# Will this change to a Trainium2 kernel pass its check?

The kernel runs 4 model parts in a row (deberta, vae, musicgen, opt350) on the 8 cores of one Trainium2 chip. It is written with Tile and Bass and kept as a source tree under src/, which a build step joins into one file. The check builds it, runs it in the instruction-level simulator with the race detector on, and compares the outputs with a reference. The source before the change passes.

## The change

~~~diff
--- /dev/null
+++ b/src/common/pipeline.py
@@ -0,0 +1,21 @@
+from src.common.counters import Counter, done
+class Group:
+    def __init__(self, products, evacuate, engine):
+        self.products, self.evacuate, self.engine = products, evacuate, engine
+def run(env, name, groups, banks, tiles):
+    nc, made = env.nc, Counter(env.tc, name + "_made")
+    engines = list({id(g.engine): g.engine for g in groups}.values())
+    out = {id(e): Counter(env.tc, f"{name}_out{i}") for i, e in enumerate(engines)}
+    freed, keys = [], {}
+    with env.tc.tile_critical(name=name, done=keys):
+        for i, g in enumerate(groups):
+            ps = banks[i % len(banks)]
+            if i >= len(banks):
+                counter, n = freed[i - len(banks)]
+                counter.wait(nc.tensor, n)
+            made.mark(g.products(ps))
+            made.wait(g.engine, i + 1)
+            counter = out[id(g.engine)]
+            freed.append((counter, counter.mark(g.evacuate(ps))))
+        keys.update(done([made, *out.values()], [*banks, *tiles]))
+
--- a/src/deberta/mlp.py
+++ b/src/deberta/mlp.py
@@ -1,5 +1,7 @@
 from src.common.env import ACT, BF
 from src.common.norms import RowStats, gained_transpose, normalize_halves
+from src.common.pipeline import Group
+from src.common.pipeline import run as pipeline
 from src.deberta.config import D, EPS, KD, KF
 HALVES = (slice(0, 384), slice(384, 768))
 PER = 4
@@ -17,7 +19,7 @@
             for i, (lhs, rhs, col) in enumerate(mine):
                 out = ps[:, :384] if col is None else ps[:, col - at.start : col - at.start + 128]
                 nc.tensor.matmul(out, lhsT=lhs, rhs=rhs if col is not None else rhs[:, at], start=False, stop=i == len(mine) - 1)
-                if i % 6 == 5:
+                if i % 6 == 2:
                     fill(1)
             self.z.append(ps[:, :384])
             self.stats.add(h, ps[:, :384])
@@ -32,15 +34,23 @@
         self.x1t = self.buf("x1T")
         gained_transpose(self.env, self.t, 128, KD, self.cols["g_a"], self.cols["b_a"], self.x1t)
     def up(self):
-        nc = self.env.nc
-        self.hid = self.buf("hid")
-        for f0 in range(0, KF, PER):
-            ps = self.env.banks("m")
-            for i, f in enumerate(range(f0, f0 + PER)):
-                for k in range(KD):
-                    nc.tensor.matmul(ps[:, i * 128 : (i + 1) * 128], lhsT=self.w["up"][:, k, 128 * f : 128 * (f + 1)], rhs=self.x1t[:, k, :], start=k == 0, stop=k == KD - 1)
-            for i, f in enumerate(range(f0, f0 + PER)):
-                nc.scalar.activation(out=self.hid[:, f, :], in_=ps[:, i * 128 : (i + 1) * 128], func=ACT.Gelu_apprx_tanh, bias=self.cols["b_up"][:, f : f + 1], scale=1.0)
+        env, w, nc = self.env, self.w["up"], self.env.nc
+        self.hid, bias, x = self.buf("hid"), self.cols["b_up"], self.x1t
+        def products(f0):
+            def emit(ps):
+                for i in range(PER):
+                    for k in range(KD):
+                        last = nc.tensor.matmul(ps[:, i * 128 : (i + 1) * 128], lhsT=w[:, k, 128 * (f0 + i) : 128 * (f0 + i + 1)], rhs=x[:, k, :], start=k == 0, stop=k == KD - 1)
+                return last
+            return emit
+        def gelus(f0):
+            def emit(ps):
+                for i in range(PER):
+                    last = nc.scalar.activation(out=self.hid[:, f0 + i, :], in_=ps[:, i * 128 : (i + 1) * 128], func=ACT.Gelu_apprx_tanh, bias=bias[:, f0 + i : f0 + i + 1], scale=1.0)
+                return last
+            return emit
+        groups = [Group(products(f), gelus(f), nc.scalar) for f in range(0, KF, PER)]
+        pipeline(env, "up", groups, [env.banks("m") for _ in range(4)], [w, x, self.hid, self.cols.t])
     def down(self, fill):
         terms = [(self.x1t[:, k, :], self.env.consts.ident[:], 128 * k) for k in range(KD)]
         terms += [(self.hid[:, k, :], self.w["down"][:, k, :], None) for k in range(KF)]
--- a/src/musicgen/layer.py
+++ b/src/musicgen/layer.py
@@ -2,6 +2,8 @@
 from src.common.exchange import Exchange, Spread
 from src.common.heads import causal_mask, two_heads
 from src.common.norms import RowStats, gained_transpose, normalize, normalize_halves
+from src.common.pipeline import Group
+from src.common.pipeline import run as pipeline
 from src.common.products import columns_product, rows_product, sum_parts, transposed
 from src.common.weave import ANY
 from src.musicgen.config import D, DM, EPS, KD, KF, KM, MASKED, OWN_D, SCALE, T
@@ -96,11 +98,18 @@
         self.hid, sums = self.buf("hid"), env.banks("g")
         for n in range(KD):
             nc.tensor.matmul(sums[:, NEXT * n : NEXT * (n + 1)], lhsT=self.y[:, 128 * n : 128 * (n + 1)], rhs=self.pick[:], start=n == 0, stop=False)
-        for f0 in (0, 2):
-            ps = env.banks("m")
-            for f in (f0, f0 + 1):
-                columns_product(env, self.w["up"], ht, KD, T, slice(128 * f, 128 * (f + 1)), ps[:, T * (f - f0) : T * (f - f0 + 1)])
-            nc.scalar.activation(out=self.hid[:, f0 : f0 + 2, :].rearrange("p f t -> p (f t)"), in_=ps[:, : 2 * T], func=ACT.Gelu_apprx_tanh)
+        def products(f0):
+            def emit(ps):
+                for f in (f0, f0 + 1):
+                    for k in range(KD):
+                        last = nc.tensor.matmul(ps[:, T * (f - f0) : T * (f - f0 + 1)], lhsT=self.w["up"][:, k, 128 * f : 128 * (f + 1)], rhs=ht[:, k, :], start=k == 0, stop=k == KD - 1)
+                return last
+            return emit
+        def gelu(f0):
+            out = self.hid[:, f0 : f0 + 2, :].rearrange("p f t -> p (f t)")
+            return lambda ps: nc.scalar.activation(out=out, in_=ps[:, : 2 * T], func=ACT.Gelu_apprx_tanh)
+        groups = [Group(products(f), gelu(f), nc.scalar) for f in range(0, KF, 2)]
+        pipeline(env, "m_up", groups, [env.banks("m"), env.banks("m")], [self.w["up"], ht, self.hid])
         nc.scalar.preload_act_table(ACT.Exp)
         for n in range(KD):
             for f in range(KF):
~~~

## Review

The diff imports Counter and done from src.common.counters and uses tile_critical with done=keys. Where are these defined and which other files in src use Counter, done( and tile_critical?

~~~text
$ grep -rnE 'Counter|done\(|done=|tile_critical|counters' src
src/deberta/attention.py:2:from src.common.counters import Counter, done
src/deberta/attention.py:17:        self.c = {n: Counter(env.tc, f"att_{n}") for n in ("wide", "narrow", "half", "min", "exp", "early", "late", "copied", "lcopied", "product", "div", "inv", "store")}
src/deberta/attention.py:107:        with self.env.tc.tile_critical(name="attention", done=keys):
src/deberta/attention.py:134:            keys.update(done(self.c.values(), self.tiles + [batches[-1].send], early))
src/common/stream.py:13:        with env.tc.tile_critical(name=f"load{self.count}", done={(sem, 16 * len(copies)): list(tiles)}):
src/common/counters.py:1:class Counter:
src/common/counters.py:12:def done(counters, tiles, early=()):
src/common/counters.py:13:    out = {(c.sem, c.n): list(tiles) for c in counters}
~~~

The grep showed Counter and done in src/common/counters.py and two other critical sections, in src/deberta/attention.py and src/common/stream.py. What do mark, wait and done do, and at which count does done release the tiles?

~~~text
$ cat -n src/common/counters.py | sed -n '1,30p'
1	class Counter:
2	    def __init__(self, tc, name):
3	        self.sem, self.n, self.seen = tc.alloc_semaphore(name), 0, {}
4	    def mark(self, inst):
5	        inst.then_inc(self.sem, 1)
6	        self.n += 1
7	        return self.n
8	    def wait(self, engine, n):
9	        if n > self.seen.get(id(engine), 0):
10	            self.seen[id(engine)] = n
11	            engine.wait_ge(self.sem, n)
12	def done(counters, tiles, early=()):
13	    out = {(c.sem, c.n): list(tiles) for c in counters}
14	    for c, n, some in early:
15	        out[(c.sem, n)] = out.get((c.sem, n), []) + list(some)
16	    return out
~~~

Lines 4-16 showed one increment per marked instruction, one wait per engine and higher count, and tiles keyed to each final count. The diff moves up in src/deberta/mlp.py into such a section: what do up, down and the fill calls around it use?

~~~text
$ cat -n src/deberta/mlp.py | sed -n '1,70p'
1	from src.common.env import ACT, BF
2	from src.common.norms import RowStats, gained_transpose, normalize_halves
3	from src.deberta.config import D, EPS, KD, KF
4	HALVES = (slice(0, 384), slice(384, 768))
5	PER = 4
6	class Main:
7	    def __init__(self, env, w, cols, vectors):
8	        self.env, self.w, self.cols, self.vectors = env, w, cols, vectors
9	        self.buf = lambda name: env.arena("dm_" + name)
10	    def _product(self, terms, bias, fill=lambda n: None):
11	        nc, one = self.env.nc, self.env.consts.row
12	        self.z, self.stats = [], RowStats(self.env, 128, 2)
13	        for h, at in enumerate(HALVES):
14	            ps = self.env.banks("a")
15	            nc.tensor.matmul(ps[:, :384], lhsT=one[0:1, :], rhs=self.vectors[0:1, bias, at], start=True, stop=False)
16	            mine = [t for t in terms if t[2] is None or at.start <= t[2] < at.stop]
17	            for i, (lhs, rhs, col) in enumerate(mine):
18	                out = ps[:, :384] if col is None else ps[:, col - at.start : col - at.start + 128]
19	                nc.tensor.matmul(out, lhsT=lhs, rhs=rhs if col is not None else rhs[:, at], start=False, stop=i == len(mine) - 1)
20	                if i % 6 == 5:
21	                    fill(1)
22	            self.z.append(ps[:, :384])
23	            self.stats.add(h, ps[:, :384])
24	    def _normalize(self):
25	        mean, rs = self.stats.finish(EPS)
26	        self.t = self.buf("t")
27	        normalize_halves(self.env, self.z, mean, rs, [self.t[:, at] for at in HALVES])
28	    def attention_output(self, mix, x):
29	        terms = [(self.env.consts.ident[:], x[:], None), *((mix[:, r, :], self.w["wo"][:, r, :], None) for r in range(8))]
30	        self._product(terms, 0)
31	        self._normalize()
32	        self.x1t = self.buf("x1T")
33	        gained_transpose(self.env, self.t, 128, KD, self.cols["g_a"], self.cols["b_a"], self.x1t)
34	    def up(self):
35	        nc = self.env.nc
36	        self.hid = self.buf("hid")
37	        for f0 in range(0, KF, PER):
38	            ps = self.env.banks("m")
39	            for i, f in enumerate(range(f0, f0 + PER)):
40	                for k in range(KD):
41	                    nc.tensor.matmul(ps[:, i * 128 : (i + 1) * 128], lhsT=self.w["up"][:, k, 128 * f : 128 * (f + 1)], rhs=self.x1t[:, k, :], start=k == 0, stop=k == KD - 1)
42	            for i, f in enumerate(range(f0, f0 + PER)):
43	                nc.scalar.activation(out=self.hid[:, f, :], in_=ps[:, i * 128 : (i + 1) * 128], func=ACT.Gelu_apprx_tanh, bias=self.cols["b_up"][:, f : f + 1], scale=1.0)
44	    def down(self, fill):
45	        terms = [(self.x1t[:, k, :], self.env.consts.ident[:], 128 * k) for k in range(KD)]
46	        terms += [(self.hid[:, k, :], self.w["down"][:, k, :], None) for k in range(KF)]
47	        self._product(terms, 1, fill)
48	        self._normalize()
49	    def result(self, out, ready):
50	        env, nc = self.env, self.env.nc
51	        gained_transpose(env, self.t[:, 128 * ready :], 128, KD - ready, self.cols["g_m"][:, ready:], self.cols["b_m"][:, ready:], out[:, ready:])
52	        ps = env.banks("t", BF, D)
53	        for k in range(KD):
54	            nc.tensor.transpose(ps[:, 128 * k : 128 * (k + 1)], out[:, k, :], env.consts.ident[:])
55	        self.y = self.buf("y")
56	        nc.scalar.copy(out=self.y[:], in_=ps[:])
~~~

Counter in src/common/counters.py takes tc.alloc_semaphore, and the diff takes four tiles from env.banks("m") in src/deberta/mlp.py. Where in src are banks, the buf tiles, semaphores and cols.t set up, and with how many slots?

~~~text
$ grep -rnE 'banks|alloc_semaphore|def buf|self\.t\b|tile_pool|arena|Arena|def fill|\.up\(|fill=' src
src/opt350/layer.py:13:        self.w, self.buf = self.weights.w, lambda n: env.arena(f"o_{n}")
src/opt350/layer.py:32:        nc, ps = self.env.nc, self.env.banks("a")
src/opt350/layer.py:39:        first, ps = ps is None, self.env.banks("a") if ps is None else ps
src/opt350/layer.py:77:        ps = env.banks("t", BF, D)
src/opt350/plan.py:1:from src.common.arena import Buf
src/opt350/attention.py:6:    kt = env.arena("o_kT")
src/opt350/attention.py:8:        ps = env.banks("t", BF, 8 * S)
src/opt350/attention.py:15:    unfold, ramp, heads = (env.arena(n)[:BH] for n in ("o_unfold", "o_ramp", "o_heads"))
src/opt350/attention.py:17:    nc.gpsimd.affine_select(out=unfold[:], in_=unfold[:], pattern=[[-2, B]], compare_op=ALU.is_ge, fill=0.0, base=0, channel_multiplier=1)
src/opt350/attention.py:18:    nc.gpsimd.affine_select(out=unfold[:], in_=unfold[:], pattern=[[2, B]], compare_op=ALU.is_ge, fill=0.0, base=1, channel_multiplier=-1)
src/opt350/attention.py:27:    nc, consts, new = env.nc, env.consts, env.arena
src/opt350/attention.py:29:    ps = env.banks("m")
src/opt350/attention.py:36:    s = env.banks("a")
src/opt350/attention.py:48:    tp = env.banks("a")
src/opt350/attention.py:52:    o = env.banks("m")
src/opt350/attention.py:57:    pl = env.banks("a")
src/opt350/weights.py:10:        t, src = self.env.arena(f"o_{name[0]}p"), self.ins[name]
src/opt350/weights.py:24:        self.rows = self.env.arena("o_rows")
src/deberta/layer.py:31:        xt = env.arena("d_xT")
src/deberta/layer.py:67:        send, send_rest = env.arena("d_send"), env.arena("d_send_rest")
src/deberta/layer.py:68:        self.mix_main, self.mix_rest = env.arena("d_mix"), env.arena("d_mix_rest")
src/deberta/inputs.py:15:        t = self.env.arena("d_x")
src/deberta/inputs.py:24:        t = self.env.arena(f"d_w{name}")
src/deberta/inputs.py:38:        t = self.env.arena("d_bv")
src/deberta/inputs.py:48:        t = self.env.arena(f"d_bias_{name}")
src/deberta/inputs.py:55:        main, rest = self.env.arena("d_own"), self.env.arena("d_own_rest")
src/deberta/inputs.py:62:        t = self.env.arena("d_wo")
src/deberta/inputs.py:72:        c, rows = Columns(env, "d_vec2", 60), env.arena("d_rows")
src/deberta/inputs.py:79:        up, down = self.env.arena("d_up"), self.env.arena("d_down")
src/deberta/mlp.py:9:        self.buf = lambda name: env.arena("dm_" + name)
src/deberta/mlp.py:10:    def _product(self, terms, bias, fill=lambda n: None):
src/deberta/mlp.py:14:            ps = self.env.banks("a")
src/deberta/mlp.py:26:        self.t = self.buf("t")
src/deberta/mlp.py:27:        normalize_halves(self.env, self.z, mean, rs, [self.t[:, at] for at in HALVES])
src/deberta/mlp.py:33:        gained_transpose(self.env, self.t, 128, KD, self.cols["g_a"], self.cols["b_a"], self.x1t)
src/deberta/mlp.py:38:            ps = self.env.banks("m")
src/deberta/mlp.py:51:        gained_transpose(env, self.t[:, 128 * ready :], 128, KD - ready, self.cols["g_m"][:, ready:], self.cols["b_m"][:, ready:], out[:, ready:])
src/deberta/mlp.py:52:        ps = env.banks("t", BF, D)
src/deberta/project.py:6:    ps = env.banks("t", BF, D)
src/deberta/project.py:11:    ps = env.banks("m")
(142 lines in all)
~~~

The mlp read showed up taking one banks tile per group, and src/deberta/inputs.py:72-79 builds Columns and d_up; the arena's definition was not in the printed lines. Where does src/common define banks and the arena?

~~~text
$ grep -rnE 'class |def |bufs|psum|PSUM|banks|alloc' src/common/arena.py
4:class Buf:
5:    def __init__(self, name, cols, dtype, first, last, bufs=1):
6:        self.name, self.cols, self.dtype, self.bufs = name, tuple(cols), dtype, bufs
12:        self.size = self.slot * bufs
13:def place(bufs, stages, limit):
15:    span = {b.name: (at[b.first], at[b.last]) for b in bufs}
16:    assert len(span) == len(bufs), "two buffers share a name"
17:    order = sorted(bufs, key=lambda b: (-(b.size * (1 + span[b.name][1] - span[b.name][0])), -b.size, b.name))
31:def peaks(bufs, stages):
33:    return {s: sum(b.size for b in bufs if at[b.first] <= i <= at[b.last]) for i, s in enumerate(stages)}
34:class Arena:
35:    def __init__(self, env, pool, bufs, stages, limit):
37:        self.bufs = {b.name: b for b in bufs}
38:        self.offsets = place(bufs, stages, limit)
39:        self.top = max(self.offsets[b.name] + b.size for b in bufs)
40:    def __call__(self, name):
41:        b = self.bufs[name]
42:        return self.pool.tile([128, *b.cols], b.dtype, name=name, offset=self.offsets[name], bufs=b.bufs)
43:class Banks:
45:    def __init__(self, pool, roles):
47:    def __call__(self, role, dtype=F32, cols=None):
50:        return self.pool.tile([128, cols], dtype, name=f"ps_{role}", tag=f"ps_{role}", offset=first * self.BANK, bufs=slots)
~~~

The grep placed Banks at src/common/arena.py lines 43-50, with role offsets and slot counts from a roles table, and the arena tiles by stage spans. How many slots does role m get, and how do placement and spans run?

~~~text
$ cat -n src/common/arena.py | sed -n '1,50p'
1	from concourse import mybir
2	from src.common.env import F32
3	ALIGN = 32
4	class Buf:
5	    def __init__(self, name, cols, dtype, first, last, bufs=1):
6	        self.name, self.cols, self.dtype, self.bufs = name, tuple(cols), dtype, bufs
7	        self.first, self.last = first, last
8	        n = mybir.dt.size(dtype)
9	        for c in self.cols:
10	            n *= c
11	        self.slot = -(-n // ALIGN) * ALIGN
12	        self.size = self.slot * bufs
13	def place(bufs, stages, limit):
14	    at = {s: i for i, s in enumerate(stages)}
15	    span = {b.name: (at[b.first], at[b.last]) for b in bufs}
16	    assert len(span) == len(bufs), "two buffers share a name"
17	    order = sorted(bufs, key=lambda b: (-(b.size * (1 + span[b.name][1] - span[b.name][0])), -b.size, b.name))
18	    placed, offsets = [], {}
19	    for b in order:
20	        lo, hi = span[b.name]
21	        busy = sorted((o, o + n) for o, n, l, h in placed if l <= hi and lo <= h)
22	        offset = 0
23	        for a, z in busy:
24	            if a - offset >= b.size:
25	                break
26	            offset = max(offset, z)
27	        assert offset + b.size <= limit, f"no room for {b.name}: {b.size} bytes from {offset}, limit {limit}"
28	        placed.append((offset, b.size, lo, hi))
29	        offsets[b.name] = offset
30	    return offsets
31	def peaks(bufs, stages):
32	    at = {s: i for i, s in enumerate(stages)}
33	    return {s: sum(b.size for b in bufs if at[b.first] <= i <= at[b.last]) for i, s in enumerate(stages)}
34	class Arena:
35	    def __init__(self, env, pool, bufs, stages, limit):
36	        self.pool, self.env = pool, env
37	        self.bufs = {b.name: b for b in bufs}
38	        self.offsets = place(bufs, stages, limit)
39	        self.top = max(self.offsets[b.name] + b.size for b in bufs)
40	    def __call__(self, name):
41	        b = self.bufs[name]
42	        return self.pool.tile([128, *b.cols], b.dtype, name=name, offset=self.offsets[name], bufs=b.bufs)
43	class Banks:
44	    BANK = 2048
45	    def __init__(self, pool, roles):
46	        self.pool, self.roles = pool, roles
47	    def __call__(self, role, dtype=F32, cols=None):
48	        first, width, slots = self.roles[role]
49	        cols = cols or width * self.BANK // mybir.dt.size(dtype)
50	        return self.pool.tile([128, cols], dtype, name=f"ps_{role}", tag=f"ps_{role}", offset=first * self.BANK, bufs=slots)
~~~

Lines 47-50 of src/common/arena.py showed first bank, width and slots from self.roles[role], but the table itself was not in them. Hazard one is four m tiles held together in a role with fewer slots. Where is Banks built and who runs the up phases?

~~~text
$ grep -rnE 'Banks\(|"m": ?\(|\bm=\(|ROLES|roles|\.up\(\)|\.down\(|mlp\.|\bfill\(|Stream\(|with_exitstack|def (run|weave|mlp|up|advance|step)' src
src/opt350/layer.py:61:    def mlp(self, fill):
src/opt350/layer.py:71:        fill()
src/opt350/layer.py:76:        fill()
src/opt350/weights.py:22:    def mlp(self):
src/deberta/inputs.py:78:    def mlp_weights(self):
src/deberta/mlp.py:21:                    fill(1)
src/deberta/mlp.py:34:    def up(self):
src/deberta/rest.py:36:    def mlp(self):
src/deberta/attention.py:97:    def run(self, batches, main):
src/musicgen/layer.py:91:    def mlp(self):
src/musicgen/weights.py:21:    def mlp(self):
src/vae/layer.py:54:        fill(1, PE)
src/vae/layer.py:67:        fill(1, PE)
src/vae/layer.py:93:        fill(1, PE)
src/schedule.py:19:ROLES = {
src/schedule.py:27:    "m": (4, 1, 4),
src/schedule.py:30:def run_all(env):
src/schedule.py:40:        env.banks = Banks(banks, ROLES)
src/schedule.py:44:    env.stream = Stream(env)
src/schedule.py:57:    d.main.up()
src/schedule.py:60:    d.main.down(rest.step)
src/common/arena.py:45:    def __init__(self, pool, roles):
src/common/arena.py:46:        self.pool, self.roles = pool, roles
src/common/arena.py:48:        first, width, slots = self.roles[role]
src/common/weave.py:7:    def step(self, n=1, kind=ANY):
src/common/norms.py:77:    def run(self, gain, bias, out):
~~~

The grep showed src/schedule.py line 27 giving role m bank 4, width 1, 4 slots, so four tiles fit in count; d.main.up() is at line 57. Which roles overlap banks 4 to 7 in this table, and what runs before, with and after up?

~~~text
$ cat -n src/schedule.py | sed -n '1,80p'
1	from concourse.bass import MemoryType
2	from src.common.arena import Arena, Banks
3	from src.common.consts import Consts, buffers
4	from src.common.stream import Stream
5	from src.common.weave import Filler
6	from src.deberta import layer as deberta
7	from src.deberta.config import MAIN0, T
8	from src.deberta.plan import BUFFERS as DEBERTA
9	from src.musicgen import layer as musicgen
10	from src.musicgen.plan import BUFFERS as MUSICGEN
11	from src.opt350 import layer as opt350
12	from src.opt350.plan import BUFFERS as OPT350
13	from src.stages import STAGES
14	from src.vae import layer as vae
15	from src.vae.config import HALO, KC, OWN
16	from src.vae.plan import BUFFERS as VAE
17	SMALL_SLOTS = 4
18	ARENA_BYTES = 188 * 1024
19	ROLES = {
20	    "t": (0, 1, 2),
21	    "o": (2, 1, 1),
22	    "sb": (3, 1, 1),
23	    "sa": (4, 2, 2),
24	    "a": (2, 1, 2),
25	    "g": (2, 1, 1),
26	    "r": (3, 1, 1),
27	    "m": (4, 1, 4),
28	    "w": (4, 1, 4),
29	}
30	def run_all(env):
31	    tc = env.tc
32	    with (
33	        tc.tile_pool(name="small", bufs=SMALL_SLOTS) as small,
34	        tc.tile_pool(name="arena", bufs=1) as arena,
35	        tc.tile_pool(name="banks", bufs=1, space=MemoryType.PSUM) as banks,
36	        tc.manual_schedule(),
37	    ):
38	        env.small_pool = small
39	        env.arena = Arena(env, arena, [*buffers(STAGES[0], STAGES[-1]), *DEBERTA, *VAE, *MUSICGEN, *OPT350], STAGES, ARENA_BYTES)
40	        env.banks = Banks(banks, ROLES)
41	        stages(env)
42	def stages(env):
43	    d, v, m, o = deberta.Layer(env), vae.Layer(env), musicgen.Layer(env), opt350.Layer(env)
44	    env.stream = Stream(env)
45	    d.load_first()
46	    env.consts = Consts(env)
47	    env.consts.warm(env, 8)
48	    hold = env.stream.hold
49	    d.project()
50	    d.attend()
51	    hold(d.mix_main[:])
52	    v.w.convs()
53	    v.w.projections()
54	    m.weights.outputs()
55	    d.main.attention_output(d.mix_main, d.own_main)
56	    v.prepare()
57	    d.main.up()
58	    rest = Filler(env.tc)
59	    rest.add(d.rest.attention_output(d.mix_rest, d.own_rest))
60	    d.main.down(rest.step)
61	    rest.drain()
62	    v.w.turn()
63	    v.share_first(d.main.t, d.cols["g_m"], d.cols["b_m"])
64	    rest.add(d.rest.mlp())
65	    d.main.result(v.xh[:, :, HALO : HALO + OWN], KC)
66	    rest.step(2)
67	    hold(v.got[:8])
68	    m.weights.source()
69	    v.first(rest.step)
70	    rest.step(2)
71	    hold(v.got[:8])
72	    m.weights.projections()
73	    v.second(rest.step)
74	    rest.add(v.w.turn_keys(), first=True)
75	    rest.step(5)
76	    hold(v.all[:])
77	    m.weights.mlp()
78	    o.weights.early()
79	    y0_main = d.collect(d.main)
80	    v.attention(rest.step)
~~~

Roles m and w share banks 4-7 and sa covers 4-7; m has 4 slots, so four tiles fit if the earlier ones are released. Hazard two: the fills in down at i % 6 == 2 may take a bank held by z. What does rest take per step?

~~~text
$ cat -n src/deberta/rest.py | sed -n '1,60p'
1	from src.common.env import ACT, ALU, BF
2	from src.common.norms import ColumnNorm
3	from src.common.weave import ANY, PE
4	from src.deberta.config import D, EPS, KD, KF, OWN_REST
5	N = OWN_REST
6	def at(j):
7	    return slice(128 * j, 128 * (j + 1))
8	class Rest:
9	    def __init__(self, env, w, cols):
10	        self.env, self.w, self.cols, self.buf = env, w, cols, lambda n: env.arena(f"dr_{n}")
11	    def _evacuate(self, ps, z, bias):
12	        b = self.cols[bias].unsqueeze(2).to_broadcast([128, KD, N])
13	        self.env.nc.vector.tensor_add(out=z[:], in0=ps[:, : KD * N].rearrange("p (k t) -> p k t", k=KD), in1=b)
14	    def _norm(self, z, which, out):
15	        norm = ColumnNorm(self.env, z, KD, N, EPS, self.buf("c"), self.buf("w"))
16	        norm.cast()
17	        yield ANY
18	        norm.center()
19	        yield ANY
20	        norm.root(self.cols[f"g_{which}"])
21	        yield ANY
22	        norm.scale(self.cols[f"b_{which}"], out[:])
23	    def _product(self, ps, j, terms):
24	        for i, (lhs, rhs) in enumerate(terms):
25	            self.env.nc.tensor.matmul(ps[:, N * j : N * (j + 1)], lhsT=lhs, rhs=rhs, start=i == 0, stop=i == len(terms) - 1)
26	    def attention_output(self, mix, x):
27	        w, ident, ps = self.w["wo"], self.env.consts.ident, self.env.banks("m")
28	        for j in range(KD):
29	            if j % 2 == 0:
30	                yield PE
31	            self._product(ps, j, [(x[:N, at(j)], ident[:N, :N]), *((w[:, r, at(j)], mix[:, r, :]) for r in range(8))])
32	        yield ANY
33	        z, self.x1 = self.buf("z"), self.buf("x1T")
34	        self._evacuate(ps, z, "b_o")
35	        yield from self._norm(z, "a", self.x1)
36	    def mlp(self):
37	        env, nc, x1, hid = self.env, self.env.nc, self.x1, self.buf("hid")
38	        for f0 in range(0, KF, 4):
39	            yield PE
40	            ps = env.banks("m")
41	            for i in range(4):
42	                for k in range(KD):
43	                    nc.tensor.matmul(ps[:, N * i : N * (i + 1)], lhsT=self.w["up"][:, k, at(f0 + i)], rhs=x1[:, k, :], start=k == 0, stop=k == KD - 1)
44	            for i in range(4):
45	                f = f0 + i
46	                nc.scalar.activation(out=hid[:, f, :], in_=ps[:, N * i : N * (i + 1)], func=ACT.Gelu_apprx_tanh, bias=self.cols["b_up"][:, f : f + 1], scale=1.0)
47	        ps = env.banks("r")
48	        for j in range(KD):
49	            yield PE
50	            self._product(ps, j, [(env.consts.ident[:], x1[:, j, :]), *((self.w["down"][:, k, at(j)], hid[:, k, :]) for k in range(KF))])
51	        yield ANY
52	        z, yt = self.buf("z"), self.buf("yT")
53	        self._evacuate(ps, z, "b_down")
54	        yield from self._norm(z, "m", yt)
55	        yield ANY
56	        ps = env.banks("t", BF, D)
57	        for k in range(KD):
58	            nc.tensor.transpose(ps[:N, at(k)], yt[:, k, :], env.consts.ident[:])
59	        self.y = self.buf("y")
60	        nc.vector.tensor_copy(out=self.y[:N, :], in_=ps[:N, :])
~~~

attention_output takes an m tile at line 27 and ends after 7 yields; eight fills ran before and ten now, so the same segments run in down. src/schedule.py line 44 builds Stream from src/common/stream.py. How do its critical sections and hold order the weight tiles that up lists?

~~~text
$ cat -n src/common/stream.py | sed -n '1,60p'
1	from src.common.env import BF
2	RING = 24
3	class Stream:
4	    def __init__(self, env):
5	        self.env = env
6	        self.sems = [env.tc.alloc_semaphore(f"load_{i}") for i in range(RING)]
7	        self.count = 0
8	    def load(self, tiles, copies, queue=None):
9	        env = self.env
10	        sem = self.sems[self.count % RING]
11	        self.count += 1
12	        queue = queue or env.nc.sync
13	        with env.tc.tile_critical(name=f"load{self.count}", done={(sem, 16 * len(copies)): list(tiles)}):
14	            for out, in_ in copies:
15	                queue.dma_start(out=out, in_=in_).then_inc(sem, 16)
16	    def hold(self, t):
17	        sync = self.env.nc.sync
18	        sync.keepalive_nop([sync.lower_ap(t)])
19	def rows_first(env, name, ap, queue=None):
20	    t = env.arena(name)
21	    env.stream.load([t], [(t[:], ap.rearrange("(k p) n -> p k n", p=128))], queue)
22	    return t
23	class Columns:
24	    def __init__(self, env, name, rows):
25	        self.env, self.name, self.rows, self.at, self.used = env, name, rows, {}, 0
26	        self.tile, self.copies = env.arena(name), []
27	    def add(self, key, vec):
28	        n = vec.shape[0] // 128
29	        self.at[key] = (self.used, n)
30	        self.copies.append((self.tile[self.used : self.used + n, :], vec.rearrange("(k p) -> k p", p=128)))
31	        self.used += n
32	        assert self.used <= self.rows
33	    def add_halves(self, key, first, second):
34	        self.at[key] = (self.used, 1)
35	        for h, vec in enumerate((first, second)):
36	            self.copies.append((self.tile[self.used : self.used + 1, 64 * h : 64 * (h + 1)], vec.unsqueeze(0)))
37	        self.used += 1
38	    def load(self, queue=None):
39	        self.env.stream.load([self.tile], self.copies, queue)
40	    def turn(self):
41	        env, n = self.env, self.used
42	        ps = env.banks("t", BF, 128)
43	        env.nc.tensor.transpose(ps[:, :n], self.tile[:n, :], env.consts.ident[:n, :n])
44	        self.t = env.arena(self.name + "T")
45	        env.nc.vector.tensor_copy(out=self.t[:, :n], in_=ps[:, :n])
46	    def __getitem__(self, key):
47	        lo, n = self.at[key]
48	        return self.t[:, lo : lo + n]
~~~

Stream lines 13-15 key each load's tiles to its own count, and Columns.turn sets the t that up lists. Hazard three: up takes four m tiles instead of six, which likely shifts later m tiles against w and sa tiles in the same banks 4-7. Which lines take these roles?

~~~text
$ grep -rnE 'banks\(\"(m|w|sa)\"|vae.*fill\(|banks\([a-z]|ht = |ht, |\(ps, tag|self\.cols, |Columns\(|for _ in range|banks = ' src
src/opt350/attention.py:29:    ps = env.banks("m")
src/opt350/attention.py:52:    o = env.banks("m")
src/opt350/weights.py:16:        self.v = Columns(self.env, "o_vec", 56)
src/deberta/layer.py:27:        self.cols, self.vectors = inp.vectors()
src/deberta/layer.py:77:        self.main = Main(env, self.mlp_w, self.cols, self.vectors)
src/deberta/inputs.py:30:        c = Columns(self.env, "d_vec1", 2)
src/deberta/inputs.py:72:        c, rows = Columns(env, "d_vec2", 60), env.arena("d_rows")
src/deberta/mlp.py:8:        self.env, self.w, self.cols, self.vectors = env, w, cols, vectors
src/deberta/mlp.py:38:            ps = self.env.banks("m")
src/deberta/project.py:11:    ps = env.banks("m")
src/deberta/project.py:62:        ps = self.env.banks("m")
src/deberta/rest.py:10:        self.env, self.w, self.cols, self.buf = env, w, cols, lambda n: env.arena(f"dr_{n}")
src/deberta/rest.py:27:        w, ident, ps = self.w["wo"], self.env.consts.ident, self.env.banks("m")
src/deberta/rest.py:40:            ps = env.banks("m")
src/deberta/attention.py:15:        self.wide, self.narrow = [env.banks("sa"), env.banks("sa")], env.banks("sb")
src/musicgen/layer.py:47:        t, ht, cols = self.buf("t"), self.buf("hT"), self.weights.cols
src/musicgen/layer.py:52:        gained_transpose(self.env, t, T, KD // times, cols[f"g_{norm}"], cols[f"b_{norm}"], ht, times)
src/musicgen/layer.py:54:    def _add_output(self, weight, mt, x, name, meanwhile):
src/musicgen/layer.py:58:        banks = [env.banks("a") for _ in HALVES]
src/musicgen/layer.py:77:        ht = self._transposed(stats, [self.got[:]], "a", 2)
src/musicgen/layer.py:78:        qt = self._copy("qT", columns_product(env, self.w["q"], ht, KD, T), -SCALE)
src/musicgen/layer.py:79:        kt = self._copy("kT", columns_product(env, self.w["k"], ht, KD, T), act=True)
src/musicgen/layer.py:80:        v = self._copy("v", rows_product(env, self.w["v"], ht, KD, T), act=True)
src/musicgen/layer.py:86:        ht = self._transposed(self.stats, self.ps, "c")
src/musicgen/layer.py:87:        qt = self._copy("qT", columns_product(env, self.w["cq"], ht, KD, T), -SCALE)
src/musicgen/layer.py:95:        ht = self._transposed(self.stats, self.ps, "m")
src/musicgen/layer.py:100:            ps = env.banks("m")
src/musicgen/layer.py:102:                columns_product(env, self.w["up"], ht, KD, T, slice(128 * f, 128 * (f + 1)), ps[:, T * (f - f0) : T * (f - f0 + 1)])
src/musicgen/weights.py:14:        self.cols = Columns(self.env, "m_vec", 48)
src/vae/conv.py:3:    banks = [env.banks("m") for _ in range(KC)]
src/vae/attention.py:39:        ps = env.banks("m")
src/vae/weights.py:13:        self.cols = Columns(env, "v_vec", 52)
src/schedule.py:40:        env.banks = Banks(banks, ROLES)
src/common/products.py:9:def columns_product(env, w, ht, steps, n, cols=slice(0, 128), ps=None):
src/common/products.py:10:    ps = ps if ps is not None else env.banks("m")[:, :n]
src/common/products.py:14:def rows_product(env, w, ht, steps, n, cols=slice(0, 128), ps=None):
src/common/products.py:15:    ps = ps if ps is not None else env.banks("m")[:n, : cols.stop - cols.start]
src/common/products.py:20:    ps = env.banks("m")[:, :cols]
src/common/arena.py:6:        self.name, self.cols, self.dtype, self.bufs = name, tuple(cols), dtype, bufs
src/common/consts.py:45:        ps = env.banks("w")
(47 lines in all)
~~~

The w role is printed in src/common/consts.py line 45 and sa in src/deberta/attention.py line 15, sa earlier than up in src/schedule.py if attend holds it; the list had 47 lines, so it is not complete. What do the docs say tile_critical releases by done?

~~~text
$ grep -rnE 'tile_critical|[Cc]ritical|done=' docs
(library or docs, not printed)
~~~

The docs lines leave it to the kernel to order a section's instructions among themselves; a tile under several done keys counts as finished once each of them is reached, and values count from entry. The bodies therefore depend on the explicit counters. Slot choice in vae fills and the entry rules were not read in full.

## Verdict

1. The change puts the up products and Gelus of src/deberta/mlp.py and src/musicgen/layer.py in a tile_critical section, and shifts the fills in down. Before, Tile ordered each matmul, activation and bank reuse; now the body depends on Counter.
2. Bank reuse: src/schedule.py line 27 gives m four slots, so the four tiles fit. From group index 4 on, the tensor engine waits for the Gelu count of the group four earlier; musicgen uses two groups and two banks.
3. Counts: made is marked by the last matmul and each out by the last activation of a group; src/common/counters.py lines 4-11 count one each. Both semaphores are new, and each has one incrementing engine.
4. Release: lines 12-13 list the banks, weights, input and hid under both final counts, and docs say all keys must be reached. Columns.t is listed too. Later readers of hid therefore wait for the last Gelu.
5. Fills: attention_output in src/deberta/rest.py has seven yields. With at most 27 terms per half, old fills were eight and new ones likely ten; the same segments run beside z. ColumnNorm's banks were not read, so this is open but light.
6. Slot order: four m tiles replace six; sa is likely finished earlier. Not read in full, so weighed as open.
7. The heaviest risk, an unguarded bank overwrite, is closed by step 2. The kernel likely passes.

Forecast: passes.

## The check

~~~text
tile_stack_deberta_vae_musicgen_opt350.py: 39 modules, 1937 lines
Relative error of output 0 in the simulator: 3.900e-03
Relative error of output 1 in the simulator: 4.738e-03
Relative error of output 2 in the simulator: 5.710e-03
Relative error of output 3 in the simulator: 1.147e-02
1 passed
~~~

## What the pass rests on

The check passed with relative errors up to 1.147e-02; that confirms the outcome, but not which wait carries it, and it does not settle the vae slot order. The four-bank reuse in pipeline.run matters if there are more than four groups. What values do KD, KF and D have in src/deberta/config.py?

~~~text
$ grep -rnE 'K[DF]|^D\b|FF|= ' src/deberta/config.py
1:T, D, E, FF = 1280, 768, 64, 3072
2:KD, KF, RT = D // 128, FF // 128, T // 128
3:EPS = 1e-05
4:SCALE = 0.125
5:MAIN0, MAIN, REST = 256, 1024, 256
6:OWN_MAIN, OWN_REST = 128, 32
7:BIAS_W = 2559
~~~

The file src/common/pipeline.py came with the change, and the passing version now holds it. The wait before bank reuse is the candidate to remove. Which lines carry the waits?

~~~text
$ cat -n src/common/pipeline.py | sed -n '1,22p'
1	from src.common.counters import Counter, done
2	class Group:
3	    def __init__(self, products, evacuate, engine):
4	        self.products, self.evacuate, self.engine = products, evacuate, engine
5	def run(env, name, groups, banks, tiles):
6	    nc, made = env.nc, Counter(env.tc, name + "_made")
7	    engines = list({id(g.engine): g.engine for g in groups}.values())
8	    out = {id(e): Counter(env.tc, f"{name}_out{i}") for i, e in enumerate(engines)}
9	    freed, keys = [], {}
10	    with env.tc.tile_critical(name=name, done=keys):
11	        for i, g in enumerate(groups):
12	            ps = banks[i % len(banks)]
13	            if i >= len(banks):
14	                counter, n = freed[i - len(banks)]
15	                counter.wait(nc.tensor, n)
16	            made.mark(g.products(ps))
17	            made.wait(g.engine, i + 1)
18	            counter = out[id(g.engine)]
19	            freed.append((counter, counter.mark(g.evacuate(ps))))
20	        keys.update(done([made, *out.values()], [*banks, *tiles]))
~~~

The config lines give KF = 3072 // 128 = 24, so with PER = 4 the deberta up makes 6 groups on 4 banks, and line 15 of src/common/pipeline.py carries the wait on freed. Is the wait on freed the one thing that orders the reuse of the first two banks?

Line 15 of src/common/pipeline.py makes the tensor engine wait until the Gelus of group i - 4 have read their bank before group i overwrites it. With 24 / 4 = 6 groups on 4 banks, groups 4 and 5 reuse the first two banks. The docs leave the order among a section's instructions to the kernel, so without line 15 no semaphore orders those reads by the scalar engine before the new matmuls. The race detector should report a data race on a PSUM bank.

~~~diff
--- a/src/common/pipeline.py
+++ b/src/common/pipeline.py
@@ -12,7 +12,6 @@
             ps = banks[i % len(banks)]
             if i >= len(banks):
                 counter, n = freed[i - len(banks)]
-                counter.wait(nc.tensor, n)
             made.mark(g.products(ps))
             made.wait(g.engine, i + 1)
             counter = out[id(g.engine)]
~~~

A data race is likely: RaceCondition in the simulator between a matmul of group 4 or 5 in the up section and a Gelu activation that reads the same PSUM bank in src/deberta/mlp.py.

~~~text
tile_stack_deberta_vae_musicgen_opt350.py: 39 modules, 1936 lines
E   concourse.bass_interp.WorkerRaceCondition: Worker process crashed during simulation: 1 (exit code 1), 2 (exit code 1), 3 (exit code 1), 4 (exit code 1), 5 (exit code 1), 6 (exit code 1), 7 (exit code 1), 8 (exit code 1)
E   Worker 1 raised bass_rust.PsumBankConflict: PSUM bank conflict (core 0): PE WRITE(ps_m_1368) and the earlier Activation READ(ps_m_1368) both use PSUM bank 5, partitions 0-31, and nothing orders them: the earlier instruction is Activation instruction #59 and engine PE is only synchronized with Activation instructions through #55. Two engines may not access one 2048-byte PSUM bank within the same 32-partition quadrant at the same time, reads included and whether or not their bytes overlap (here partitions 0-127 on Activation and 0-127 on PE): the bank is one single-ported RAM per partition and the hardware does not arbitrate. On trn2 the NEFF runs to completion and NRT reports TRAINIUM_NC_ERROR_TYPE_PSUM_COLLISION (NRT_EXEC_COMPLETED_WITH_ERR, code 1004), a colliding read can return corrupted data and a colliding Activation or DVE write is mostly dropped; measured for every pairing of a PE write, an Activation read or write and a DVE read or write in one block, clean across quadrants and across banks. Order the two with a semaphore wait, or put them on different banks. (neuron-cc's
E   Prior Instruction I-1402 : ACT Activation out=[dt.bfloat16@dm_hid_1367_set+384:[[3072, 128], [1, 128]]] in=[dt.float32@ps_m_1368_set+384:[[512, 128], [1, 128]], dt.float32@d_vec2T_1224_set+3:[[60, 128], [1, 1]], 1, 0] func=ActivationFunctionType.Gelu_apprx_tanh  update:S[up_out0]++1 layer=timed_kernel
E   Current Instruction I-1490 :  PE Matmult out=[dt.float32@ps_m_1368_set:[[512, 128], [1, 128]]] in=[dt.bfloat16@dm_x1T_1339_set:[[768, 128], [1, 128]], dt.bfloat16@d_up_499_set+2048:[[18432, 128], [1, 128]]] start_tensor_calc=True stop_tensor_calc=False tile_size=(128, 128) tile_position=(0, 0)  layer=timed_kernel
E   Prior READ AP: PhysicalAccessPattern(ap=[[512, 128], [1, 128]], offset=384, dtype=dt.float32, dynamic_ap_info=None, memref='ps_m_1368', memsetref='ps_m_1368_set', shape_register=None, bass_ap=None)
E   Current WRITE AP: PhysicalAccessPattern(ap=[[512, 128], [1, 128]], offset=0, dtype=dt.float32, dynamic_ap_info=None, memref='ps_m_1368', memsetref='ps_m_1368_set', shape_register=None, bass_ap=None)
E   Prior Instruction Traceback:
E     File "test_sim_stack_deberta_vae_musicgen_opt350.py", line 1161, in test_tile_stack_deberta_vae_musicgen_opt350
E       _rtest()
E     File "test_sim_stack_deberta_vae_musicgen_opt350.py", line 867, in test_tile_stack_deberta_vae_musicgen_opt350
E       _ret = tile_stack_deberta_vae_musicgen_opt350_kernel(tc, ins, outs)
E     File "src/main.py:21, in tile_stack_deberta_vae_musicgen_opt350_kernel
E       schedule__run_all(common_env__Env(tc, ins, outs))
E     File "src/schedule.py:41, in schedule__run_all
E       schedule__stages(env)
E     File "src/schedule.py:57, in schedule__stages
E       d.main.up()
E     File "src/deberta/mlp.py:53, in up
E       common_pipeline__run(env, "up", groups, [env.banks("m") for _ in range(4)], [w, x, self.hid, self.cols.t])
E     File "src/common/pipeline.py:18, in common_pipeline__run
E       freed.append((counter, counter.mark(g.evacuate(ps))))
E     File "src/deberta/mlp.py:49, in emit
E       last = nc.scalar.activation(out=self.hid[:, f0 + i, :], in_=ps[:, i * 128 : (i + 1) * 128], func=common_env__ACT.Gelu_apprx_tanh, bias=bias[:, f0 + i : f0 + i + 1], scale=1.0)
E   Current Instruction Traceback:
E     File "test_sim_stack_deberta_vae_musicgen_opt350.py", line 1161, in test_tile_stack_deberta_vae_musicgen_opt350
E       _rtest()
E     File "test_sim_stack_deberta_vae_musicgen_opt350.py", line 867, in test_tile_stack_deberta_vae_musicgen_opt350
E       _ret = tile_stack_deberta_vae_musicgen_opt350_kernel(tc, ins, outs)
E     File "src/main.py:21, in tile_stack_deberta_vae_musicgen_opt350_kernel
E       schedule__run_all(common_env__Env(tc, ins, outs))
E     File "src/schedule.py:41, in schedule__run_all
E       schedule__stages(env)
E     File "src/schedule.py:57, in schedule__stages
E       d.main.up()
E     File "src/deberta/mlp.py:53, in up
E       common_pipeline__run(env, "up", groups, [env.banks("m") for _ in range(4)], [w, x, self.hid, self.cols.t])
E     File "src/common/pipeline.py:15, in common_pipeline__run
E       made.mark(g.products(ps))
E     File "src/deberta/mlp.py:43, in emit
E       last = nc.tensor.matmul(ps[:, i * 128 : (i + 1) * 128], lhsT=w[:, k, 128 * (f0 + i) : 128 * (f0 + i + 1)], rhs=x[:, k, :], start=k == 0, stop=k == deberta_config__KD - 1)
E   (The other workers' errors are in this exception's `raised`, and on stderr.)
1 failed
~~~

## Why

In src/deberta/mlp.py, up forms six groups on four m tiles, so groups 4 and 5 reuse the first two. In src/common/pipeline.py, line 15 of the passing version makes the tensor engine wait for up_out0, which the last Gelu of the group four earlier increments. Without that line the run failed: a group 4 matmul wrote ps_m_1368 while nothing ordered it after group 0's last Gelu read. Worker 1 reported PsumBankConflict for this pair; the read at offset 384 and the write at offset 0 share bank 5. The runs do not isolate the made waits, the done keys, the moved fills or the musicgen section.

In these runs, the check passed where reuse of an m bank in up was ordered after the Gelus reading it, and failed where nothing ordered the two.

Read before the verdict: src/common/counters.py:1-30, src/deberta/mlp.py:1-70, src/common/arena.py:1-50, src/schedule.py:1-80, src/deberta/rest.py:1-60, src/common/stream.py:1-60.
